# Will this change to a Trainium2 kernel pass its check?

The kernel runs 3 model parts in a row (siglip, confl, internlm) on the 8 cores of one Trainium2 chip. It is written with Tile and Bass and kept as a source tree under src/, which a build step joins into one file. The check builds it, runs it in the instruction-level simulator with the race detector on, and compares the outputs with a reference. The source before the change passes.

## The change

~~~diff
--- a/src/common/attention.py
+++ b/src/common/attention.py
@@ -1,5 +1,4 @@
 from concourse import mybir
-from src.common.warm import warm
 ALU = mybir.AluOpType
 ACT = mybir.ActivationFunctionType
 AX = mybir.AxisListType
@@ -58,14 +57,14 @@
 def out(nc, a, s, n, i, mix, bias, dh, rows):
     nc.vector.wait_ge(s.at_v, n + max(i, 3) + 1)
     nc.vector.tensor_scalar(mix(i % 2, i // 4), region(a, i, dh, rows), bias(i % 2), None, ALU.add).then_inc(s.at_x, 1)
-def run(nc, a, s, n, q, k, v, mix, bias, dh, rows, idle, between):
+def run(nc, a, s, n, q, k, v, mix, bias, dh, rows, fill, between):
     score(nc, a, s, n, 0, q, k)
     peak(nc, a, s, n, 0)
     power(nc, a, s, n, 0)
     for i in (1, 2):
         score(nc, a, s, n, i, q, k)
         peak(nc, a, s, n, i)
-    warm(nc, a, idle, PV[0][0])
+    fill()
     for i in range(COMBOS + 2):
         if i + 1 < COMBOS:
             power(nc, a, s, n, i + 1)
--- a/src/confl/attn.py
+++ b/src/confl/attn.py
@@ -1,9 +1,9 @@
 from src.common import attention, mlp, own
+from src.common.warm import warm
 from src.confl import chain, plan
 from src.confl.config import D, DH, W
 def run(nc, a, s, stream, n, outs, pieces, k0):
     nc.tensor.wait_ge(s.rot_dve, 7)
-    nc.tensor.wait_ge(s.rot_act, 4)
     rows = lambda hd: slice(64 * hd, 64 * hd + 64)
     q = lambda hd, t: a["qT"][:, hd, t * 128 : t * 128 + 128]
     k = lambda hd: a["kT"][:, 0, :]
@@ -11,8 +11,9 @@
     mix = lambda hd, h: a["mixT"][rows(hd), 0, h * 256 : h * 256 + 256]
     out = lambda h: project(nc, a, s, stream, h, outs, tuple(x + 2 * h * y for x, y in zip(pieces, (2, 1, 1))))
     half0 = out(0)
-    rest = lambda: nc.tensor.wait_ge(s.rot_dve, 8)
-    attention.run(nc, a, s, n, q, k, v, mix, lambda hd: 0.0, DH, 64, 5, {0: [rest], 8: half0[0:2], 9: half0[2:4]})
+    rest = lambda: (nc.tensor.wait_ge(s.rot_dve, 8), nc.tensor.wait_ge(s.rot_act, 4))
+    fill = lambda: warm(nc, a, 5, attention.PV[0][0])
+    attention.run(nc, a, s, n, q, k, v, mix, lambda hd: 0.0, DH, 64, fill, {0: [rest], 8: half0[0:2], 9: half0[2:4]})
     mlp.down(out(1), {})
     for h in range(2):
         own.seed(nc, a, s, h, k0, W)
--- a/src/siglip/attn.py
+++ b/src/siglip/attn.py
@@ -1,15 +1,22 @@
 from src.common import attention, mlp
-from src.siglip import chain, plan
+from src.siglip import chain, plan, qkv
 from src.siglip.config import D, DH
 def run(nc, a, s, stream):
     q = lambda hd, t: a["qT"][:, hd, t * 128 : t * 128 + 128]
     k = lambda hd: a["kT"][:, hd, :]
     v = lambda c, hd: a["V"][:, c, hd * DH : hd * DH + DH]
     mix = lambda hd, h: a["mixT"][0:DH, hd, h * 256 : h * 256 + 256]
-    for sem in (s.qk_dve, s.qk_act, s.v_act, s.v_dve):
+    for sem in (s.qk_dve, s.qk_act):
         nc.tensor.wait_ge(sem, 2)
+    def fill():
+        qkv.keys(nc, a, s, 1, (0, 1))
+        qkv.keep_q(nc, a, s, 1)
+        qkv.values(nc, a, s)
+    def rest():
+        for sem, n in ((s.qk_dve, 4), (s.v_act, 2), (s.v_dve, 2)):
+            nc.tensor.wait_ge(sem, n)
     half0 = project(nc, a, s, stream, 0)
-    attention.run(nc, a, s, 0, q, k, v, mix, lambda hd: a["qkvb"][0:DH, 4 + hd : 5 + hd], DH, 0, 5, {8: half0[0:3], 9: half0[3:6]})
+    attention.run(nc, a, s, 0, q, k, v, mix, lambda hd: a["qkvb"][0:DH, 4 + hd : 5 + hd], DH, 0, fill, {0: [rest], 8: half0[0:3], 9: half0[3:6]})
     mlp.down(project(nc, a, s, stream, 1), {})
     chain.loaded(nc, s, stream)
     chain.collect(nc, a, s, 0)
--- a/src/siglip/qkv.py
+++ b/src/siglip/qkv.py
@@ -6,6 +6,7 @@
 ALU = mybir.AluOpType
 ACT = mybir.ActivationFunctionType
 BANKS = (4, 7, 5, 6)
+V = (2, 6)
 def clear(nc, a, s):
     for n in ("sw_o", "qT", "kT", "mixT"):
         x = nc.gpsimd.memset(a[n][64:128, :, :], 0.0)
@@ -33,32 +34,35 @@
 def biases(nc, a, s, cols):
     nc.vector.wait_ge(s.fold_pe, 1)
     nc.vector.tensor_tensor(a["qkvb"][0:DH, :], a.f32(FOLD, 6)[0:DH, :], cols[0:DH, 0:6], ALU.add).then_inc(s.fold_dve, 1)
-def keys(nc, a, s, h):
+def keys(nc, a, s, h, parts):
     t, hall, w = nc.tensor, a[f"hall{h}"], a["sg_qkv"]
     t.wait_ge(s.gat[h], ARRIVE)
-    for g in range(4):
+    for g in parts:
         i, hd = g // 2, g % 2
         t.wait_ge(*((s.fold_w, 1), (s.fold_k, 1))[i])
         if g == 3 and h == 0:
             t.wait_ge(s.own_dve[1], 2)
+        if h and not i:
+            t.wait_ge(s.qk_dve, hd + 1)
         ps = a.f32(BANKS[g])[0:DH, h * 256 : h * 256 + 256]
         for c in range(K):
             x = t.matmul(ps, w[:, i, c, hd * DH : hd * DH + DH], tokens.half(hall, c), start=c == 0, stop=c == K - 1, skip_group_check=True)
         x.then_inc(s.qk_pe, 1)
-def keep(nc, a, s):
+def keep_q(nc, a, s, h):
+    nc.vector.wait_ge(s.zero, 2)
     nc.vector.wait_ge(s.fold_dve, 1)
-    for eng in (nc.vector, nc.scalar, nc.tensor):
-        eng.wait_ge(s.zero, 2)
-    for g in range(4):
-        i, hd = g // 2, g % 2
-        ps, b = a.f32(BANKS[g])[0:DH, :], a["qkvb"][0:DH, g : g + 1]
-        if i:
-            nc.scalar.wait_ge(s.fold_dve, 1)
-            nc.scalar.wait_ge(s.qk_pe, 5 + g)
-            nc.scalar.activation(a["kT"][0:DH, hd, :], ps, ACT.Identity, bias=b).then_inc(s.qk_act, 1)
-        else:
-            nc.vector.wait_ge(s.qk_pe, 5 + g)
-            nc.vector.tensor_scalar(a["qT"][0:DH, hd, :], ps, b, SCALE, ALU.add, ALU.mult).then_inc(s.qk_dve, 1)
+    cols = slice(h * 256, h * 256 + 256)
+    for hd in range(HEADS):
+        nc.vector.wait_ge(s.qk_pe, 6 * h + hd + 1)
+        ps, b = a.f32(BANKS[hd])[0:DH, cols], a["qkvb"][0:DH, hd : hd + 1]
+        nc.vector.tensor_scalar(a["qT"][0:DH, hd, cols], ps, b, SCALE, ALU.add, ALU.mult).then_inc(s.qk_dve, 1)
+def keep_k(nc, a, s):
+    nc.scalar.wait_ge(s.zero, 2)
+    nc.scalar.wait_ge(s.fold_dve, 1)
+    for hd in range(HEADS):
+        nc.scalar.wait_ge(s.qk_pe, 5 + hd)
+        ps, b = a.f32(BANKS[2 + hd])[0:DH, :], a["qkvb"][0:DH, 2 + hd : 3 + hd]
+        nc.scalar.activation(a["kT"][0:DH, hd, :], ps, ACT.Identity, bias=b).then_inc(s.qk_act, 1)
 def order(nc, a, s, h):
     eng, sem = ((nc.scalar, s.h1_act), (nc.vector, s.h1_dve))[h]
     out = a["h1"][:, :, h * 256 : h * 256 + 256].rearrange("p c (u r i) -> p c u r i", u=2, r=8)
@@ -68,10 +72,12 @@
 def values(nc, a, s):
     t, h1, w = nc.tensor, a["h1"], a["sg_qkv"]
     t.wait_ge(s.fold_w, 2)
-    t.wait_ge(s.fold_dve, 1)
+    t.wait_ge(s.qk_act, 2)
     for u in range(4):
-        ps = a.f32((u + 2) % 4, QKV)
+        ps = a.f32(V[u % 2], QKV)
         u % 2 or t.wait_ge(s.h1_dve if u else s.h1_act, 1)
+        if u > 1:
+            t.wait_ge((s.v_act, s.v_dve)[u % 2], 1)
         for c in range(K):
             x = t.matmul(ps, h1[:, c, u * 128 : u * 128 + 128], w[:, 2, c, :], start=c == 0, stop=c == K - 1)
         x.then_inc(s.v_pe, 1)
--- a/src/siglip/start.py
+++ b/src/siglip/start.py
@@ -18,10 +18,11 @@
     qkv.scale(nc, a, s, stream, 2)
     entry.residual(nc, a)
     qkv.biases(nc, a, s, cols)
-    for h in range(2):
-        qkv.keys(nc, a, s, h)
-        qkv.order(nc, a, s, h)
-        h or small()
-    qkv.keep(nc, a, s)
-    qkv.values(nc, a, s)
+    qkv.keys(nc, a, s, 0, range(4))
+    qkv.order(nc, a, s, 0)
+    small()
+    qkv.keep_q(nc, a, s, 0)
+    qkv.keys(nc, a, s, 1, (2, 3))
+    qkv.keep_k(nc, a, s)
+    qkv.order(nc, a, s, 1)
 
~~~

## Review

The diff moves siglip's second-half query, its query copy and the value products into the fill call inside attention.run, after three score steps. This look at the hunked file src/common/attention.py asks which PSUM banks the scores, the peaks and the PV products use, and which semaphores stand ahead of and behind the fill call.

~~~text
$ cat -n src/common/attention.py | sed -n '1,80p'
1	from concourse import mybir
2	from src.common.warm import warm
3	ALU = mybir.AluOpType
4	ACT = mybir.ActivationFunctionType
5	AX = mybir.AxisListType
6	COMBOS = 8
7	SCORES = (0, 1, 3)
8	PV = ((2, 2), (4, 7))
9	def score(nc, a, s, n, i, q, k):
10	    if n + i > 2:
11	        nc.tensor.wait_ge(s.at_e, n + i - 2)
12	    nc.tensor.matmul(a.f32(SCORES[i % 3]), q(i % 2, i // 2), k(i % 2), start=True, stop=True).then_inc(s.at_s, 1)
13	def peak(nc, a, s, n, i):
14	    nc.vector.wait_ge(s.at_s, n + i + 1)
15	    nc.vector.tensor_reduce(a["sm"][:, i % 4, 0:1], a.f32(SCORES[i % 3]), AX.X, ALU.max, negate=True).then_inc(s.at_m, 1)
16	def power(nc, a, s, n, i):
17	    sm = a["sm"][:, i % 4, :]
18	    nc.scalar.wait_ge(s.at_m, n + i + 1)
19	    if n + i > 2:
20	        nc.scalar.wait_ge(s.at_t, n + i - 2)
21	    nc.scalar.activation(a["P"][:, i % 3, :], a.f32(SCORES[i % 3]), ACT.Exp, bias=sm[:, 0:1], accum_out=sm[:, 1:2]).then_inc(s.at_e, 1)
22	def scale(nc, a, s, n, i):
23	    sm, last = a["sm"][:, i % 4, :], i == COMBOS - 1
24	    nc.vector.wait_ge(s.at_e, n + i + 1)
25	    nc.vector.reciprocal(sm[:, 2:3], sm[:, 1:2]).then_inc(s.at_r, 1)
26	    eng = nc.vector if last else nc.gpsimd
27	    if last:
28	        eng.drain()
29	        eng.wait_ge(s.at_p, n + i)
30	    else:
31	        eng.wait_ge(s.at_r, n + i + 1)
32	    if n + i > 2:
33	        eng.wait_ge(s.at_t, n + i - 2)
34	    eng.tensor_scalar(a["inverse"][:, i % 3, :], a["ident"][:, :], sm[:, 2:3], None, ALU.mult).then_inc(s.at_p, 1)
35	def turn(nc, a, s, n, i):
36	    t, P, ps = nc.tensor, a["P"][:, i % 3, :], a.f32(5 + i % 2)
37	    t.wait_ge(s.at_p, n + i + 1)
38	    if n + i > 1:
39	        t.wait_ge(s.at_c, n + i - 1)
40	    for c in range(4):
41	        x = t.matmul(ps[:, c * 128 : c * 128 + 128], P[:, c * 128 : c * 128 + 128], a["inverse"][:, i % 3, :], start=True, stop=True, skip_group_check=True)
42	    x.then_inc(s.at_t, 1)
43	def keep(nc, a, s, n, i):
44	    nc.scalar.wait_ge(s.at_t, n + i + 1)
45	    if n + i > 1:
46	        nc.scalar.wait_ge(s.at_v, n + i - 1)
47	    nc.scalar.copy(a["PT"][:, i % 2, :], a.f32(5 + i % 2)).then_inc(s.at_c, 1)
48	def region(a, i, dh, rows):
49	    lo, col = rows * (i % 2), 0 if rows or i // 4 else 256 * (i % 2)
50	    return a.bank[PV[i // 4][i % 2]][lo : lo + dh, col : col + 256]
51	def weigh(nc, a, s, n, i, v, dh, rows):
52	    nc.tensor.wait_ge(s.at_c, n + i + 1)
53	    c0 = (i // 2 % 2) * 128
54	    po = region(a, i, dh, rows)[:, c0 : c0 + 128]
55	    for c in range(4):
56	        x = nc.tensor.matmul(po, v(c, i % 2), a["PT"][:, i % 2, c * 128 : c * 128 + 128], start=c == 0, stop=c == 3, skip_group_check=True)
57	    x.then_inc(s.at_v, 1)
58	def out(nc, a, s, n, i, mix, bias, dh, rows):
59	    nc.vector.wait_ge(s.at_v, n + max(i, 3) + 1)
60	    nc.vector.tensor_scalar(mix(i % 2, i // 4), region(a, i, dh, rows), bias(i % 2), None, ALU.add).then_inc(s.at_x, 1)
61	def run(nc, a, s, n, q, k, v, mix, bias, dh, rows, idle, between):
62	    score(nc, a, s, n, 0, q, k)
63	    peak(nc, a, s, n, 0)
64	    power(nc, a, s, n, 0)
65	    for i in (1, 2):
66	        score(nc, a, s, n, i, q, k)
67	        peak(nc, a, s, n, i)
68	    warm(nc, a, idle, PV[0][0])
69	    for i in range(COMBOS + 2):
70	        if i + 1 < COMBOS:
71	            power(nc, a, s, n, i + 1)
72	        if i < COMBOS:
73	            scale(nc, a, s, n, i)
74	        if i == 6:
75	            for j in (2, 3):
76	                out(nc, a, s, n, j, mix, bias, dh, rows)
77	        if i + 3 < COMBOS:
78	            score(nc, a, s, n, i + 3, q, k)
79	            peak(nc, a, s, n, i + 3)
80	        if 0 < i <= COMBOS:
~~~

Scores use banks 0, 1 and 3 (line 7), PV banks 2, 4 and 7 (line 8), turn banks 5 and 6 (line 36); line 68 is where fill goes, after scores and peaks 0 to 2 and power 0, so V banks 2 and 6 meet PV and turn. Where does the rest of run, from line 80, place between[0] against turn and weigh?

~~~text
$ cat -n src/common/attention.py | sed -n '78,100p'
78	            score(nc, a, s, n, i + 3, q, k)
79	            peak(nc, a, s, n, i + 3)
80	        if 0 < i <= COMBOS:
81	            keep(nc, a, s, n, i - 1)
82	        if i > 1:
83	            weigh(nc, a, s, n, i - 2, v, dh, rows)
84	            if i > COMBOS - 1:
85	                out(nc, a, s, n, i - 2, mix, bias, dh, rows)
86	        if i < COMBOS:
87	            turn(nc, a, s, n, i)
88	        for step in between.get(i, ()):
89	            step()
~~~

This look at the file of the largest hunk, src/siglip/qkv.py, asks on which engines and banks the fold, the keys, the order copies and the values run, and what evacuates banks 2 and 6 and which semaphores those copies raise.

~~~text
$ cat -n src/siglip/qkv.py | sed -n '1,80p'
1	from concourse import mybir
2	from src.common import tokens
3	from src.common.exchange import ARRIVE
4	from src.siglip import plan
5	from src.siglip.config import DH, HEADS, K, QKV, SCALE
6	ALU = mybir.AluOpType
7	ACT = mybir.ActivationFunctionType
8	BANKS = (4, 7, 5, 6)
9	def clear(nc, a, s):
10	    for n in ("sw_o", "qT", "kT", "mixT"):
11	        x = nc.gpsimd.memset(a[n][64:128, :, :], 0.0)
12	        n in ("sw_o", "mixT") and x.then_inc(s.zero, 1)
13	FOLD = 3
14	def fold(nc, a, s, stream, part):
15	    t, w, ps, bias = nc.tensor, a["sw_qkv"], a.f32(FOLD, 6), a["biasA"]
16	    t.wait_ge(s.col_dve, 1)
17	    t.wait_ge(*stream.at(plan.WQ + part))
18	    for hd in range(HEADS):
19	        out = ps[0:DH, 2 * part + hd : 2 * part + hd + 1]
20	        for c in range(K):
21	            x = t.matmul(out, w[:, part, c, hd * DH : hd * DH + DH], bias[:, c : c + 1], start=c == 0, stop=c == K - 1, skip_group_check=True)
22	    part == 2 and x.then_inc(s.fold_pe, 1)
23	def scale(nc, a, s, stream, i):
24	    nc.vector.wait_ge(*stream.at(plan.WQ + i))
25	    gain = a["gainA"][:, :].unsqueeze(2).broadcast_to([128, K, QKV])
26	    nc.vector.tensor_tensor(a["sg_qkv"][:, i, :, :], a["sw_qkv"][:, i, :, :], gain, ALU.mult).then_inc(s.fold_w, 1)
27	def scale_k(nc, a, s, stream):
28	    nc.scalar.wait_ge(s.col_dve, 1)
29	    nc.scalar.wait_ge(*stream.at(plan.WK))
30	    for c in range(K):
31	        x = nc.scalar.activation(a["sg_qkv"][:, 1, c, :], a["sw_qkv"][:, 1, c, :], ACT.Copy, scale=a["gainA"][:, c : c + 1])
32	    x.then_inc(s.fold_k, 1)
33	def biases(nc, a, s, cols):
34	    nc.vector.wait_ge(s.fold_pe, 1)
35	    nc.vector.tensor_tensor(a["qkvb"][0:DH, :], a.f32(FOLD, 6)[0:DH, :], cols[0:DH, 0:6], ALU.add).then_inc(s.fold_dve, 1)
36	def keys(nc, a, s, h):
37	    t, hall, w = nc.tensor, a[f"hall{h}"], a["sg_qkv"]
38	    t.wait_ge(s.gat[h], ARRIVE)
39	    for g in range(4):
40	        i, hd = g // 2, g % 2
41	        t.wait_ge(*((s.fold_w, 1), (s.fold_k, 1))[i])
42	        if g == 3 and h == 0:
43	            t.wait_ge(s.own_dve[1], 2)
44	        ps = a.f32(BANKS[g])[0:DH, h * 256 : h * 256 + 256]
45	        for c in range(K):
46	            x = t.matmul(ps, w[:, i, c, hd * DH : hd * DH + DH], tokens.half(hall, c), start=c == 0, stop=c == K - 1, skip_group_check=True)
47	        x.then_inc(s.qk_pe, 1)
48	def keep(nc, a, s):
49	    nc.vector.wait_ge(s.fold_dve, 1)
50	    for eng in (nc.vector, nc.scalar, nc.tensor):
51	        eng.wait_ge(s.zero, 2)
52	    for g in range(4):
53	        i, hd = g // 2, g % 2
54	        ps, b = a.f32(BANKS[g])[0:DH, :], a["qkvb"][0:DH, g : g + 1]
55	        if i:
56	            nc.scalar.wait_ge(s.fold_dve, 1)
57	            nc.scalar.wait_ge(s.qk_pe, 5 + g)
58	            nc.scalar.activation(a["kT"][0:DH, hd, :], ps, ACT.Identity, bias=b).then_inc(s.qk_act, 1)
59	        else:
60	            nc.vector.wait_ge(s.qk_pe, 5 + g)
61	            nc.vector.tensor_scalar(a["qT"][0:DH, hd, :], ps, b, SCALE, ALU.add, ALU.mult).then_inc(s.qk_dve, 1)
62	def order(nc, a, s, h):
63	    eng, sem = ((nc.scalar, s.h1_act), (nc.vector, s.h1_dve))[h]
64	    out = a["h1"][:, :, h * 256 : h * 256 + 256].rearrange("p c (u r i) -> p c u r i", u=2, r=8)
65	    src = a[f"hall{h}"][:, :, :].rearrange("p r (c u i) -> p c u r i", u=2, i=16)
66	    eng.wait_ge(s.gat[h], ARRIVE)
67	    (eng.tensor_copy if h else eng.copy)(out, src).then_inc(sem, 1)
68	def values(nc, a, s):
69	    t, h1, w = nc.tensor, a["h1"], a["sg_qkv"]
70	    t.wait_ge(s.fold_w, 2)
71	    t.wait_ge(s.fold_dve, 1)
72	    for u in range(4):
73	        ps = a.f32((u + 2) % 4, QKV)
74	        u % 2 or t.wait_ge(s.h1_dve if u else s.h1_act, 1)
75	        for c in range(K):
76	            x = t.matmul(ps, h1[:, c, u * 128 : u * 128 + 128], w[:, 2, c, :], start=c == 0, stop=c == K - 1)
77	        x.then_inc(s.v_pe, 1)
78	        eng, sem = ((nc.scalar, s.v_act), (nc.vector, s.v_dve))[u % 2]
79	        eng.wait_ge(s.v_pe, u + 1)
80	        (eng.tensor_copy if u % 2 else eng.copy)(a["V"][:, u, 0:QKV], ps).then_inc(sem, 1)
~~~

src/common/attention.py lines 88 to 89 run between[0] after turn 0 and before score 4, keep 0 and weigh 0; qkv.py lines 68 to 80 show scalar and vector evacuating V. Open hazards: P or sm sharing bytes with hall1, h1 or sg_qkv, banks 0, 1 and 2, and counts. Which lines of src name hall, the attention tiles and the moved semaphores?

~~~text
$ grep -rnE 'hall|"(P|PT|sm|inverse|h1|V|qT|kT|mixT|sg_qkv|qkvb)"|s\.(qk_|v_act|v_dve|v_pe|h1_|rot_act|zero)' src
src/internlm/mix.py:36:    exchange.gather(nc, s, a["hall0"][:, :, 0:256], a["mixI"][:, :, :].rearrange("p g b -> p (g b)"), s.gat[0])
src/internlm/mix.py:46:        x = t.matmul(ps, a["hall0"][:, r, g * 128 : g * 128 + 128], a["iw_o"][:, k, :], start=False, stop=k == 15, skip_group_check=True)
src/internlm/spread.py:26:    exchange.gather(nc, s, a["hall1"][:, :, 0:256], a["hsend1"][:, 0:256], s.gat[1])
src/internlm/qkv.py:31:            x = t.matmul(a.bank[bank][:, lo : lo + B], w, tokens.tile(a["hall1"], c, 1), start=c == 0, stop=c == K - 1)
src/common/tokens.py:1:def half(hall, c):
src/common/tokens.py:2:    return hall[:, :, c * 32 : c * 32 + 32].rearrange("p r (u i) -> p u r i", u=2)
src/common/tokens.py:3:def tile(hall, c, u):
src/common/tokens.py:4:    return hall[:, :, c * 32 + u * 16 : c * 32 + u * 16 + 16]
src/common/mlp.py:6:    t, hall, hid = nc.tensor, a[f"hall{h}"], a[f"hid{h}"]
src/common/mlp.py:15:            i = t.matmul(ps[0:rows, :], w(c, m), tokens.half(hall, c), start=c == 0, stop=c == K - 1)
src/common/plan.py:19:                ("vecC", F, 128, 64), ("taps", F, 128, 17), ("brow", BF, 4, 8, 288), ("qkvb", F, 128, 6))
src/common/plan.py:28:    yield chain(22528, 55296, *both("hall", 128, 8, 288), *both("part", 128, 2, 1152), *both("recv", 128, 2, 1152), *both("hid", 128, 5, 256))
src/common/plan.py:30:    yield chain(31744, 40960, ("h1", BF, 128, 9, 512))
src/common/plan.py:33:    yield chain(55296, 67776, ("qT", BF, 128, 2, 512), ("kT", BF, 128, 2, 512), ("V", BF, 128, 4, 144), ("P", BF, 128, 3, 512),
src/common/plan.py:34:                ("PT", BF, 128, 2, 512), ("mixT", BF, 128, 2, 512), ("sm", F, 128, 4, 4))
src/common/plan.py:40:    yield chain(68288, 70336, ("inverse", BF, 128, 3, 128))
src/common/plan.py:55:    yield chain(191968, 208352, ("rowT", BF, 1, 2048), ("sg_qkv", BF, 128, 3, 9, 144))
src/common/own.py:74:    exchange.gather(nc, s, a[f"hall{h}"][:, :, 0:W], a[f"hsend{h}"][:, 0:W], s.gat[h])
src/common/attention.py:15:    nc.vector.tensor_reduce(a["sm"][:, i % 4, 0:1], a.f32(SCORES[i % 3]), AX.X, ALU.max, negate=True).then_inc(s.at_m, 1)
src/common/attention.py:17:    sm = a["sm"][:, i % 4, :]
src/common/attention.py:21:    nc.scalar.activation(a["P"][:, i % 3, :], a.f32(SCORES[i % 3]), ACT.Exp, bias=sm[:, 0:1], accum_out=sm[:, 1:2]).then_inc(s.at_e, 1)
src/common/attention.py:23:    sm, last = a["sm"][:, i % 4, :], i == COMBOS - 1
src/common/attention.py:34:    eng.tensor_scalar(a["inverse"][:, i % 3, :], a["ident"][:, :], sm[:, 2:3], None, ALU.mult).then_inc(s.at_p, 1)
src/common/attention.py:36:    t, P, ps = nc.tensor, a["P"][:, i % 3, :], a.f32(5 + i % 2)
src/common/attention.py:41:        x = t.matmul(ps[:, c * 128 : c * 128 + 128], P[:, c * 128 : c * 128 + 128], a["inverse"][:, i % 3, :], start=True, stop=True, skip_group_check=True)
src/common/attention.py:47:    nc.scalar.copy(a["PT"][:, i % 2, :], a.f32(5 + i % 2)).then_inc(s.at_c, 1)
src/common/attention.py:56:        x = nc.tensor.matmul(po, v(c, i % 2), a["PT"][:, i % 2, c * 128 : c * 128 + 128], start=c == 0, stop=c == 3, skip_group_check=True)
src/confl/attn.py:6:    nc.tensor.wait_ge(s.rot_act, 4)
src/confl/attn.py:8:    q = lambda hd, t: a["qT"][:, hd, t * 128 : t * 128 + 128]
src/confl/attn.py:9:    k = lambda hd: a["kT"][:, 0, :]
src/confl/attn.py:10:    v = lambda c, hd: a["V"][:, c, hd * DH : hd * DH + DH]
src/confl/attn.py:11:    mix = lambda hd, h: a["mixT"][rows(hd), 0, h * 256 : h * 256 + 256]
src/confl/attn.py:21:    lhs = lambda m, u: a["mixT"][:, 0, h * 256 + u * 128 : h * 256 + u * 128 + 128]
src/confl/conv.py:13:    t, hall, w = nc.tensor, a[f"hall{h}"], a["cw_pw1"]
src/confl/conv.py:18:            x = t.matmul(a.f32(GLU[h][i], 256), w[:, i, c, :], tokens.half(hall, c), start=c == 0, stop=c == K - 1)
src/confl/conv.py:62:            nc.scalar.activation(a["mixT"][:, 0, h * 256 : h * 256 + 256], a.b16(2 + h, 256), ACT.Silu, bias=vec("b_dw"), scale=vec("g_dw")).then_inc(s.cv_act, 1)
src/confl/conv.py:64:    lhs = lambda m, u: a["mixT"][:, 0, h * 256 + u * 128 : h * 256 + u * 128 + 128]
src/confl/qkv.py:12:    t, v, hall, w = nc.tensor, nc.vector, a[f"hall{h}"], a["cw_qkv"]
src/confl/qkv.py:17:            t.wait_ge(*((s.rot_dve, 1), (s.rot_dve, 2), (s.rot_act, 1))[i])
src/confl/qkv.py:19:            x = t.matmul(a.f32(ACC[i], 256), w[:, i, c, :], tokens.half(hall, c), start=c == 0, stop=c == K - 1)
(77 lines in all)
~~~

From the diff's calls to attention.run, warm, keys and keep, this look asks which files in src call them, and where rot_dve and the memory layout are defined.

~~~text
$ grep -rnE 'attention\.|warm|qkv\.(keys|keep|values|order|fold|clear)|rot_dve|SemaphoreHandle|alloc|\bP\b.*\bPT\b' src
src/schedule.py:8:from src.common.warm import table, warm
src/schedule.py:31:    warm(nc, a, 5, 4)
src/schedule.py:35:    warm(nc, a, 4, 4)
src/schedule.py:38:    warm(nc, a, 7, 4)
src/schedule.py:43:    cqkv.clear(nc, a, s)
src/schedule.py:49:    warm(nc, a, 3, 4)
src/schedule.py:69:    warm(nc, a, 4, 5)
src/schedule.py:87:    warm(nc, a, 5, 2)
src/schedule.py:89:    warm(nc, a, 4, 2)
src/schedule.py:111:    warm(nc, a, 5, 2)
src/schedule.py:115:        iqkv.fold(nc, a, s, stream, C(f"ilm_g{t}"), t)
src/schedule.py:136:    warm(nc, a, 20, 0)
src/internlm/mix.py:3:from src.common.warm import warm
src/internlm/mix.py:42:    warm(nc, a, 10, 1)
src/common/warm.py:1:def warm(nc, a, n, bank):
src/common/arena.py:9:        slab = nc.alloc_sbuf_tensor("arena", [128, nbytes], mybir.dt.uint8)
src/common/arena.py:12:        self.bank = [nc.alloc_psum_tensor(f"bank{i}", [128, 512], F32) for i in range(BANKS)]
src/common/arena.py:18:            self.t[name] = self.nc.alloc_sbuf_tensor_at(name, shape, dtype, offset=self.base + offset)
src/common/stream.py:4:        self.ring, self.place = [tc.alloc_semaphore(f"load{i}") for i in range(RING)], {}
src/common/attention.py:2:from src.common.warm import warm
src/common/attention.py:68:    warm(nc, a, idle, PV[0][0])
src/common/sems.py:4:v_act v_dve res_pe h1_act h1_dve vec_in cst_dve vec_pe vec_dve rot_pe rot_dve
src/common/sems.py:13:            setattr(self, n, tc.alloc_semaphore(n))
src/common/sems.py:15:            setattr(self, n, [tc.alloc_semaphore(f"{n}{h}") for h in range(2)])
src/common/sems.py:17:            setattr(self, n, tc.alloc_semaphore(n, fresh=True))
src/confl/attn.py:5:    nc.tensor.wait_ge(s.rot_dve, 7)
src/confl/attn.py:14:    rest = lambda: nc.tensor.wait_ge(s.rot_dve, 8)
src/confl/attn.py:15:    attention.run(nc, a, s, n, q, k, v, mix, lambda hd: 0.0, DH, 64, 5, {0: [rest], 8: half0[0:2], 9: half0[2:4]})
src/confl/qkv.py:17:            t.wait_ge(*((s.rot_dve, 1), (s.rot_dve, 2), (s.rot_act, 1))[i])
src/confl/qkv.py:24:            v.tensor_scalar(raw[:, cols], a.f32(ACC[i], 256), vec("b_k" if i else "b_q"), 1.0 if i else SCALE, ALU.add, ALU.mult).then_inc(s.rot_dve, 1)
src/confl/qkv.py:30:        t.wait_ge(s.rot_dve, 4 * h + (ORDER[h].index(i) + 1))
src/confl/qkv.py:58:            v.tensor_tensor(dst[:, 0, cols], raw[:, cols], t1, ALU.add).then_inc(s.rot_dve, 1)
src/confl/qkv.py:61:            v.tensor_tensor(dst[64:128, 1, cols], raw[64:128, cols], t1[64:128, :], ALU.add).then_inc(s.rot_dve, 1)
src/siglip/start.py:12:    qkv.clear(nc, a, s)
src/siglip/start.py:15:        qkv.fold(nc, a, s, stream, part)
src/siglip/start.py:22:        qkv.keys(nc, a, s, h)
src/siglip/start.py:23:        qkv.order(nc, a, s, h)
src/siglip/start.py:25:    qkv.keep(nc, a, s)
src/siglip/start.py:26:    qkv.values(nc, a, s)
src/siglip/attn.py:12:    attention.run(nc, a, s, 0, q, k, v, mix, lambda hd: a["qkvb"][0:DH, 4 + hd : 5 + hd], DH, 0, 5, {8: half0[0:3], 9: half0[3:6]})
~~~

The search showed src/common/plan.py lines 28, 30, 33, 40 and 55 placing hall, h1, the attention tiles and sg_qkv, with 37 of its 77 lines hidden; the second search showed rot_dve in src/confl/qkv.py between lines 17 and 61. In confl/qkv.py, what do rot_act 1 to 4 and rot_dve 7 and 8 write?

~~~text
$ cat -n src/confl/qkv.py | sed -n '1,75p'
1	from concourse import mybir
2	from src.common import mlp, tokens
3	from src.common.exchange import ARRIVE
4	from src.confl import plan
5	from src.confl.config import K, SCALE
6	ALU = mybir.AluOpType
7	ACT = mybir.ActivationFunctionType
8	ACC, SWAP, VT = (0, 1, 4), (7, 2), 3
9	ORDER = ((0, 1), (1, 0))
10	SWAPPED = (3, 5)
11	def project(nc, a, s, stream, h, arrived, vec):
12	    t, v, hall, w = nc.tensor, nc.vector, a[f"hall{h}"], a["cw_qkv"]
13	    cols = slice(h * 256, h * 256 + 256)
14	    def part(i, n):
15	        t.wait_ge(*stream.at(plan.WQ + i))
16	        if h:
17	            t.wait_ge(*((s.rot_dve, 1), (s.rot_dve, 2), (s.rot_act, 1))[i])
18	        for c in range(K):
19	            x = t.matmul(a.f32(ACC[i], 256), w[:, i, c, :], tokens.half(hall, c), start=c == 0, stop=c == K - 1)
20	        x.then_inc(s.rot_pe, 1)
21	        if i < 2:
22	            v.wait_ge(s.rot_pe, 6 * h + n)
23	            raw = a["qraw"] if i == 0 else a["kraw"]
24	            v.tensor_scalar(raw[:, cols], a.f32(ACC[i], 256), vec("b_k" if i else "b_q"), 1.0 if i else SCALE, ALU.add, ALU.mult).then_inc(s.rot_dve, 1)
25	        else:
26	            nc.scalar.wait_ge(s.rot_pe, 6 * h + n)
27	            nc.scalar.activation(a["vraw"][:, h, :], a.f32(ACC[2], 256), ACT.Identity, bias=vec("b_v")).then_inc(s.rot_act, 1)
28	    def swap(i):
29	        mlp.free(nc, s, SWAP[i])
30	        t.wait_ge(s.rot_dve, 4 * h + (ORDER[h].index(i) + 1))
31	        t.matmul(a.f32(SWAP[i], 256), a["swap"][:, :], (a["qraw"], a["kraw"])[i][:, cols], start=True, stop=True).then_inc(s.rot_pe, 1)
32	    t.wait_ge(s.gat[h], ARRIVE * arrived)
33	    first, second = ORDER[h]
34	    part(first, 1)
35	    part(second, 2)
36	    swap(first)
37	    part(2, 4)
38	    swap(second)
39	    mlp.free(nc, s, VT)
40	    t.wait_ge(s.rot_act, 2 * h + 1)
41	    for u in range(2):
42	        x = t.transpose(a.b16(VT, 256)[:, u * 128 : u * 128 + 128], a["vraw"][:, h, u * 128 : u * 128 + 128], a["ident"][:, :])
43	    x.then_inc(s.rot_pe, 1)
44	def clear(nc, a, s):
45	    nc.vector.wait_ge(s.at_s, 8)
46	    nc.vector.memset(a["qT"][64:128, 0, :], 0.0)
47	    nc.vector.memset(a["qT"][0:64, 1, :], 0.0)
48	def rotate(nc, a, s, h):
49	    v, cols = nc.vector, slice(h * 256, h * 256 + 256)
50	    for n, i in enumerate(ORDER[h]):
51	        raw, dst = ((a["qraw"], a["qT"]), (a["kraw"], a["kT"]))[i]
52	        t1 = a["rt"][:, i, :]
53	        v.wait_ge(s.rot_pe, 6 * h + SWAPPED[n])
54	        v.tensor_tensor(t1, a.f32(SWAP[i], 256), a["sinT"][:, cols], ALU.mult)
55	        v.tensor_tensor(raw[:, cols], raw[:, cols], a["cosT"][:, cols], ALU.mult)
56	        v.drain()
57	        if i:
58	            v.tensor_tensor(dst[:, 0, cols], raw[:, cols], t1, ALU.add).then_inc(s.rot_dve, 1)
59	        else:
60	            v.tensor_tensor(dst[0:64, 0, cols], raw[0:64, cols], t1[0:64, :], ALU.add)
61	            v.tensor_tensor(dst[64:128, 1, cols], raw[64:128, cols], t1[64:128, :], ALU.add).then_inc(s.rot_dve, 1)
62	    nc.scalar.wait_ge(s.rot_pe, 6 * h + 6)
63	    nc.scalar.copy(a["V"][:, 2 * h : 2 * h + 2, 0:128], a.b16(VT, 256).rearrange("p (u e) -> p u e", u=2)).then_inc(s.rot_act, 1)
~~~

The lines of src/common/plan.py seen so far gave start and end bytes without all the tiles that may overlap them. This look asks which tiles share the bytes of hall1, h1, sg_qkv, P, sm and V.

~~~text
$ cat -n src/common/plan.py | sed -n '1,65p'
1	from concourse import mybir
2	BF, F = mybir.dt.bfloat16, mybir.dt.float32
3	SLAB = 208896
4	def chain(o, end, *items):
5	    out = {}
6	    for name, dtype, *shape in items:
7	        n = 4 if dtype == F else 2
8	        for s in shape[1:]:
9	            n *= s
10	        out[name] = (o, shape, dtype)
11	        o += -(-n // 32) * 32
12	    assert o <= end, (items[0][0], o, end)
13	    return out
14	def constants():
15	    yield chain(0, 2176, ("ident", BF, 128, 128), ("sel", BF, 128, 2, 32), ("gsum", F, 128, 128), ("selg", BF, 4, 128),
16	                ("perm", BF, 128, 128), ("fold", F, 128, 32), ("ident32", F, 128, 128), ("junk", F, 128, 8), ("ones", F, 128, 1))
17	    yield chain(208352, 208896, ("ones1", F, 1, 128), ("eps", F, 1, 2, 2))
18	    yield chain(2176, 11072, ("biasA", BF, 128, 9), ("gainA", F, 128, 9), ("vecS", F, 128, 64),
19	                ("vecC", F, 128, 64), ("taps", F, 128, 17), ("brow", BF, 4, 8, 288), ("qkvb", F, 128, 6))
20	def owner():
21	    both = lambda name, dtype, n: ((name + "0", dtype, 128, n), (name + "1", dtype, 128, n))
22	    yield chain(11072, 22528, ("xown", F, 128, 2, 288), *both("xn", BF, 288), *both("tmp", F, 288),
23	                *both("hsend", BF, 288), ("st", F, 128, 2, 6), ("mv", F, 128, 2, 2), ("tot", F, 128, 2, 4), ("nw", F, 128, 2, 8),
24	                *both("y0_", BF, 288), *both("y1_", BF, 256), ("y2", BF, 128, 256),
25	                ("selh", BF, 128, 2, 32), ("selgh", BF, 4, 128))
26	def exchange():
27	    both = lambda name, *shape: ((name + "0", BF, *shape), (name + "1", BF, *shape))
28	    yield chain(22528, 55296, *both("hall", 128, 8, 288), *both("part", 128, 2, 1152), *both("recv", 128, 2, 1152), *both("hid", 128, 5, 256))
29	    yield chain(50176, 55296, ("y2all", BF, 128, 8, 256))
30	    yield chain(31744, 40960, ("h1", BF, 128, 9, 512))
31	    yield chain(50176, 55296, ("x64", BF, 64, 1152))
32	def scratch():
33	    yield chain(55296, 67776, ("qT", BF, 128, 2, 512), ("kT", BF, 128, 2, 512), ("V", BF, 128, 4, 144), ("P", BF, 128, 3, 512),
34	                ("PT", BF, 128, 2, 512), ("mixT", BF, 128, 2, 512), ("sm", F, 128, 4, 4))
35	    yield chain(55296, 67776, ("rowS", BF, 1, 5632))
36	    yield chain(67776, 86272, ("cs", BF, 128, 2, 4, 32), ("cexp", BF, 128, 8, 128), ("cosT", BF, 128, 512), ("sinT", BF, 128, 512),
37	                ("swap", BF, 128, 128), ("diag", BF, 128, 15, 128), ("uT", BF, 128, 526), ("qraw", BF, 128, 512), ("kraw", BF, 128, 512),
38	                ("vraw", BF, 128, 2, 256), ("rt", F, 128, 2, 256), ("sig", F, 128, 2, 256), ("cst", F, 128, 4, 6), ("cmv", F, 128, 4, 2),
39	                ("csq", F, 128, 2, 4), ("ctot", F, 128, 2, 4), ("cstall", F, 128, 8, 8), ("cn", BF, 128, 4, 128))
40	    yield chain(68288, 70336, ("inverse", BF, 128, 3, 128))
41	    yield chain(67776, 86272, ("it1", F, 128, 256), ("it2", F, 128, 128), ("rot", F, 128, 128), ("prod", F, 128, 256), ("vT", BF, 128, 128),
42	                ("vN", BF, 128, 128), ("qI", BF, 128, 128, 2), ("sT", F, 128, 256), ("im", F, 128, 4), ("isum", F, 128, 8),
43	                ("iP", F, 128, 2, 128), ("iPb", BF, 128, 2, 128), ("idiag", BF, 128, 2, 128), ("iPT", BF, 128, 128, 2), ("mixI", BF, 128, 2, 128), ("y2o", BF, 128, 256))
44	def weights():
45	    yield chain(86272, 94464, ("normS", BF, 128, 2, 288), ("normL", BF, 128, 10, 256))
46	    yield chain(94880, 128480, ("sw_qkv", BF, 128, 3, 9, 144), ("sw_o", BF, 128, 2, 1152), ("sw_up", BF, 128, 9, 538), ("sw_down", BF, 128, 5, 1152))
47	    yield chain(94464, 102656, ("v0", BF, 128, 32, 128))
48	    yield chain(102656, 110848, ("v1", BF, 128, 32, 128))
49	    yield chain(112096, 128480, ("v2", BF, 128, 32, 128), ("v3", BF, 128, 32, 128))
50	    yield chain(128480, 175584, ("cw_f1up", BF, 128, 8, 512), ("cw_f1down", BF, 128, 4, 1024), ("cw_qkv", BF, 128, 3, 8, 128), ("cw_o", BF, 128, 1, 1024),
51	                ("cw_pw1", BF, 128, 2, 8, 128), ("cw_pw2", BF, 128, 1, 1024), ("cw_f2up", BF, 128, 8, 512), ("cw_f2down", BF, 128, 4, 1024))
52	    yield chain(128480, 144864, ("iw_q", BF, 128, 16, 256), ("iw_k", BF, 128, 16, 128), ("iw_v", BF, 128, 16, 128))
53	    yield chain(144864, 153056, ("iw_o", BF, 128, 16, 256))
54	    yield chain(175584, SLAB, ("kTc", BF, 128, 128, 128))
55	    yield chain(191968, 208352, ("rowT", BF, 1, 2048), ("sg_qkv", BF, 128, 3, 9, 144))
56	    yield chain(175584, 191968, ("rowC", BF, 1, 4096))
57	def tables():
58	    for part in (constants, owner, exchange, scratch, weights):
59	        yield from part()
~~~

The lines of src/siglip/start.py printed so far, 12, 15, 22, 23, 25 and 26, show the call order but not small nor the arguments of entry. This look asks where the entry and small stand before scores 0 to 2 enter banks 0, 1 and 3.

~~~text
$ cat -n src/siglip/start.py | sed -n '1,40p'
1	from src.common import own
2	from src.siglip import entry, qkv
3	from src.siglip.config import W
4	def run(nc, a, s, stream, cols, finish, small):
5	    for h in range(2):
6	        entry.statistics(nc, a, s, h)
7	    for h in range(2):
8	        own.average(nc, a, s, h, -1)
9	    for h in range(2):
10	        entry.settle(nc, a, s, h)
11	        own.launch(nc, a, s, h, -1, W, h == 0)
12	    qkv.clear(nc, a, s)
13	    qkv.scale_k(nc, a, s, stream)
14	    for part in range(3):
15	        qkv.fold(nc, a, s, stream, part)
16	    qkv.scale(nc, a, s, stream, 0)
17	    finish()
18	    qkv.scale(nc, a, s, stream, 2)
19	    entry.residual(nc, a)
20	    qkv.biases(nc, a, s, cols)
21	    for h in range(2):
22	        qkv.keys(nc, a, s, h)
23	        qkv.order(nc, a, s, h)
24	        h or small()
25	    qkv.keep(nc, a, s)
26	    qkv.values(nc, a, s)
~~~

src/schedule.py appeared in the search with warm calls between lines 31 and 136, and with the call of cqkv.clear at line 43. This look asks what stands between confl qkv and confl attention.

~~~text
$ cat -n src/schedule.py | sed -n '18,90p'
18	ACT = mybir.ActivationFunctionType
19	BF = mybir.dt.bfloat16
20	def blocks(nc, a, s, stream, vs, vc, full):
21	    S, C = (lambda n: a["vecS"][:, vs.col[n] :]), (lambda n: a["vecC"][:, vc.col[n] :])
22	    C1 = lambda n: C(n)[:, 0:1]
23	    key = lambda c: keys.chunk(nc, a, s, stream, c, (4, 7))
24	    got = lambda h, k, factor, seeded=False: chain.collect(nc, a, s, h, k, factor, seeded)
25	    take = lambda h: chain.handover(nc, a, s, h, 1, 288)
26	    go = lambda h, k, n: chain.settle(nc, a, s, h, k, n)
27	    out = lambda h, k: own.launch(nc, a, s, h, k, 256)
28	    keep = lambda h, k: own.save(nc, a, s, h, k, 256)
29	    sattn.run(nc, a, s, stream)
30	    table(nc, a, ACT.Gelu_apprx_tanh, 0)
31	    warm(nc, a, 5, 4)
32	    schain.settle(nc, a, s, 0)
33	    own.launch(nc, a, s, 0, 0, 288)
34	    schain.collect(nc, a, s, 1)
35	    warm(nc, a, 4, 4)
36	    schain.settle(nc, a, s, 1)
37	    own.launch(nc, a, s, 1, 0, 288)
38	    warm(nc, a, 7, 4)
39	    up_bias = a["vecS"][:, vs.col["b_up"] : vs.col["b_up"] + 4], S("b_up_t")
40	    sff.up(nc, a, s, stream, 0, up_bias, {})
41	    tables.loaded(nc, s, stream)
42	    tables.expand(nc, a, s, stream, a["taps"])
43	    cqkv.clear(nc, a, s)
44	    sff.down(nc, a, s, stream, 0, {})
45	    sff.up(nc, a, s, stream, 1, up_bias, {3: lambda: take(0), 4: lambda: go(0, 1, 0)})
46	    sff.down(nc, a, s, stream, 1, {1: lambda: out(0, 1)})
47	    table(nc, a, ACT.Silu, 1)
48	    tables.turn(nc, a, s)
49	    warm(nc, a, 3, 4)
50	    up1 = lambda h, hooks: ff.up(nc, a, s, stream, h, "f1", 10 + 4 * h, 3, C("b_f1up"), cplan.F1UP, hooks)
51	    down1 = lambda h, hooks: ff.down(nc, a, s, stream, h, "f1", 10 + 4 * h, (24 + 4 * h, 20 + 4 * h, 4), cplan.F1DOWN, hooks)
52	    up1(0, {2: lambda: take(1), 3: lambda: go(1, 1, 0)})
53	    down1(0, {0: lambda: out(1, 1)})
54	    nc.tensor.wait_ge(s.tab_dve, 3)
55	    key(0)
56	    nc.tensor.wait_ge(s.up_act, 14)
57	    up1(1, {2: lambda: got(0, 2, 0.5), 3: lambda: go(0, 2, 1)})
58	    down1(1, {})
59	    nc.gpsimd.wait_ge(s.sct[1][1], ARRIVE * 3)
60	    out(0, 2)
61	    own.seed(nc, a, s, 1, 2, 256)
62	    key(1)
63	    got(1, 2, 0.5, True)
64	    go(1, 2, 1)
65	    nc.tensor.wait_ge(s.kt_act, 4)
66	    cqkv.project(nc, a, s, stream, 0, 4, C1)
67	    out(1, 2)
68	    cqkv.rotate(nc, a, s, 0)
69	    warm(nc, a, 4, 5)
70	    cqkv.project(nc, a, s, stream, 1, 4, C1)
71	    table(nc, a, ACT.Exp, 2)
72	    cqkv.rotate(nc, a, s, 1)
73	    keep(1, 2)
74	    outputs.send(nc, s, s.yout0, *((full[0], a[f"y0_{h}"][:, :], h) for h in range(2)))
75	    attn.run(nc, a, s, stream, 8, 4, (32, 28, 4), 3)
76	    table(nc, a, ACT.Sigmoid, 3)
77	    go(0, 3, 2)
78	    out(0, 3)
79	    key(2)
80	    keep(0, 3)
81	    got(1, 3, 1.0, True)
82	    go(1, 3, 2)
83	    out(1, 3)
84	    keep(1, 3)
85	    for b in range(4):
86	        mlp.free(nc, s, b)
87	    warm(nc, a, 5, 2)
88	    conv.glu(nc, a, s, stream, 0, 5, C1)
89	    warm(nc, a, 4, 2)
90	    conv.glu(nc, a, s, stream, 1, 5, C1)
~~~

Plan.py puts h1 (31744) past hall1 and P inside 55296 to 67776, clear of both; start.py leaves small's banks unseen. In confl/qkv.py line 63 copies V from bank 3 (VT, line 8) and raises rot_act 4; score 2 writes bank 3 before rest. Does a tensor wait, in table, save or send or another one, stand between schedule.py lines 71 and 75?

~~~text
$ grep -rnE 'nc\.tensor\.wait_ge|s\.rot_act|s\.at_e|def (table|send|save|warm)|s\.rot_dve, [78]' src
src/prologue.py:23:    nc.tensor.wait_ge(s.con_dve, 1)
src/prologue.py:75:    nc.tensor.wait_ge(s.col_dve, 1)
src/schedule.py:54:    nc.tensor.wait_ge(s.tab_dve, 3)
src/schedule.py:56:    nc.tensor.wait_ge(s.up_act, 14)
src/schedule.py:65:    nc.tensor.wait_ge(s.kt_act, 4)
src/schedule.py:92:    nc.tensor.wait_ge(s.kt_act, 6)
src/schedule.py:99:    nc.tensor.wait_ge(s.kt_act, 10)
src/schedule.py:103:    nc.tensor.wait_ge(s.cv_dve, 4)
src/internlm/mix.py:9:    nc.tensor.wait_ge(s.il_dve, 1)
src/internlm/spread.py:12:    nc.tensor.wait_ge(s.il_sq, 1)
src/internlm/spread.py:13:    nc.tensor.wait_ge(s.own_dve[1], own_done)
src/internlm/scores.py:57:    nc.tensor.wait_ge(s.il_dve, 5)
src/common/warm.py:1:def warm(nc, a, n, bank):
src/common/warm.py:5:def table(nc, a, func, i):
src/common/outputs.py:10:def send(nc, s, sem, *parts):
src/common/outputs.py:19:def send_columns(nc, s, every, src, sem):
src/common/mlp.py:24:        nc.tensor.wait_ge(*s.pieces.pop(bank))
src/common/plan.py:57:def tables():
src/common/own.py:51:    nc.tensor.wait_ge(s.own_dve[h], 2 * k + 3)
src/common/own.py:69:def save(nc, a, s, h, k, W):
src/common/attention.py:11:        nc.tensor.wait_ge(s.at_e, n + i - 2)
src/common/attention.py:21:    nc.scalar.activation(a["P"][:, i % 3, :], a.f32(SCORES[i % 3]), ACT.Exp, bias=sm[:, 0:1], accum_out=sm[:, 1:2]).then_inc(s.at_e, 1)
src/common/attention.py:24:    nc.vector.wait_ge(s.at_e, n + i + 1)
src/common/attention.py:52:    nc.tensor.wait_ge(s.at_c, n + i + 1)
src/confl/tables.py:34:        nc.tensor.wait_ge(*stream.at(i))
src/confl/attn.py:5:    nc.tensor.wait_ge(s.rot_dve, 7)
src/confl/attn.py:6:    nc.tensor.wait_ge(s.rot_act, 4)
src/confl/attn.py:14:    rest = lambda: nc.tensor.wait_ge(s.rot_dve, 8)
src/confl/conv.py:58:        nc.tensor.wait_ge(s.cv_dve, n + 1)
src/confl/qkv.py:17:            t.wait_ge(*((s.rot_dve, 1), (s.rot_dve, 2), (s.rot_act, 1))[i])
src/confl/qkv.py:27:            nc.scalar.activation(a["vraw"][:, h, :], a.f32(ACC[2], 256), ACT.Identity, bias=vec("b_v")).then_inc(s.rot_act, 1)
src/confl/qkv.py:40:    t.wait_ge(s.rot_act, 2 * h + 1)
src/confl/qkv.py:63:    nc.scalar.copy(a["V"][:, 2 * h : 2 * h + 2, 0:128], a.b16(VT, 256).rearrange("p (u e) -> p u e", u=2)).then_inc(s.rot_act, 1)
src/siglip/ff.py:13:    nc.tensor.wait_ge(*stream.at(plan.DOWN_T))
src/siglip/chain.py:6:        nc.tensor.wait_ge(*stream.at(load))
src/siglip/attn.py:10:        nc.tensor.wait_ge(sem, 2)
src/siglip/entry.py:11:    nc.tensor.wait_ge(s.res_in[h], 32)
~~~

The grep showed tensor waits on rot_act at confl/qkv.py lines 17 and 40 and confl/attn.py line 6 alone; it listed save and send as definitions without bodies. The call keep(1, 2) of schedule.py line 73 runs own.save at src/common/own.py line 69. Do own.py's save, average and launch place a tensor wait or use banks 0, 1 or 3?

~~~text
$ cat -n src/common/own.py | sed -n '18,82p'
18	def seed(nc, a, s, h, k, W):
19	    t, ps, direct = nc.tensor, a.f32(BANK + h, W), k in DIRECT[h]
20	    t.wait_ge(s.own_dve[h], 2 * k + 2)
21	    t.wait_ge(s.own_act[h], sum(j < k for j in DIRECT[h]))
22	    if direct:
23	        t.matmul(ps, a["ident32"][:, :], a["xown"][:, h, 0:W], start=True, stop=False, skip_group_check=True)
24	    epsilon(nc, a, h, k, not direct)
25	    t.matmul(ps, ones(a, h, k)[1][:, :], a["brow"][:, BIAS[k], 0:W], start=False, stop=False, skip_group_check=True)
26	def total(nc, a, s, h, k, W):
27	    t, ps, recv, sel = nc.tensor, a.f32(BANK + h, W), a[f"recv{h}"], ones(a, h, k)[0]
28	    for u in range(2):
29	        t.wait_ge(s.sct[h][u], ARRIVE * (k + 1))
30	        for g in range(4):
31	            i = t.matmul(ps[32 * g : 32 * g + 32, :], sel[:, u, :], recv[:, u, g * W : g * W + W], start=False, stop=u == 1, skip_group_check=True)
32	    i.then_inc(s.own_pe[h], 1)
33	def add(nc, a, s, h, k, W, factor):
34	    v, x = nc.vector, a["xown"][:, h, 0:W]
35	    v.drain()
36	    v.wait_ge(s.own_pe[h], 2 * k + 2)
37	    if k not in DIRECT[h]:
38	        v.scalar_tensor_tensor(x, a.f32(BANK + h, W), factor, x, ALU.mult, ALU.add)
39	        v.drain()
40	def update(nc, a, s, h, k, W, factor=1.0):
41	    add(nc, a, s, h, k, W, factor)
42	    rows(nc, a, s, h, place(a, h, k, W))
43	def rows(nc, a, s, h, x):
44	    v, st, mv = nc.vector, a["st"][:, h, :], a["mv"][:, h, :]
45	    v.bn_stats(st, x)
46	    v.drain()
47	    v.bn_aggr(mv, st)
48	    v.drain()
49	    v.scalar_tensor_tensor(mv[:, 1:2], mv[:, 0:1], mv[:, 0:1], mv[:, 1:2], ALU.mult, ALU.add).then_inc(s.own_dve[h], 1)
50	def average(nc, a, s, h, k):
51	    nc.tensor.wait_ge(s.own_dve[h], 2 * k + 3)
52	    nc.tensor.matmul(stat(a, h), a["gsum"][:, :], a["mv"][:, h, :], start=False, stop=True, skip_group_check=True).then_inc(s.own_pe[h], 1)
53	def moments(nc, a, s, h, k):
54	    v, ps, tot = nc.vector, stat(a, h), a["tot"][:, h, :]
55	    v.wait_ge(s.own_pe[h], 2 * k + 3)
56	    v.tensor_scalar(tot[:, 2:3], ps[:, 0:1], ps[:, 0:1], ps[:, 1:2], ALU.mult, ALU.subtract)
57	    return ps[:, 0:1], rsqrt1(v, tot[:, 2:3], a["nw"][:, h, :])
58	def normalize(nc, a, s, h, k, W, gain, bias):
59	    v, xn, tmp = nc.vector, a[f"xn{h}"][:, 0:W], a[f"tmp{h}"][:, 0:W]
60	    mean, r = moments(nc, a, s, h, k)
61	    v.scalar_tensor_tensor(tmp, place(a, h, k, W), mean, gain, ALU.subtract, ALU.mult)
62	    v.drain()
63	    v.scalar_tensor_tensor(xn, tmp, r, bias, ALU.mult, ALU.add)
64	    turn(nc, a, s, h, W)
65	def turn(nc, a, s, h, W):
66	    v, xn, K = nc.vector, a[f"xn{h}"][:, 0:W], W // 32
67	    v.drain()
68	    v.transpose(a[f"hsend{h}"][:, 0:W].rearrange("p (c t) -> p c t", c=K), xn.rearrange("p (q c) -> p c q", c=K)).then_inc(s.own_dve[h], 1)
69	def save(nc, a, s, h, k, W):
70	    nc.scalar.wait_ge(s.own_dve[h], 2 * k + 4)
71	    nc.scalar.copy(a["xown"][:, h, 0:W], place(a, h, k, W)).then_inc(s.own_act[h], 1)
72	def launch(nc, a, s, h, k, W, hold=True):
73	    nc.gpsimd.wait_ge(s.own_dve[h], 2 * k + 4)
74	    exchange.gather(nc, s, a[f"hall{h}"][:, :, 0:W], a[f"hsend{h}"][:, 0:W], s.gat[h])
75	    if hold:
76	        nc.gpsimd.wait_ge(s.gat[h], ARRIVE * (k + 2))
~~~

Lines 50 to 76 of own.py put save on the scalar engine and launch on gpsimd; neither has a tensor wait or a bank 3 access, save for place, which was not shown. That leaves bank 3 in confl unguarded so far. The siglip side stays open: who uses banks 0, 1, 2 and 6 before the first scores, and what is small?

~~~text
$ grep -rnE 'small|BANK\b|BANK =|f32\([0-36]\b|b16\([0-36]\b|bank\[[0-36]\]|def (stat|place)|(siglip|start|sstart)\.run' src
src/prologue.py:30:def small(nc, a, s, stream, ins, rows):
src/schedule.py:163:        start.run(nc, a, s, stream, a["vecS"][:, vs.col["b_q"] :], lambda: prologue.columns(nc, a, s, vs, vt, vc),
src/schedule.py:164:                  lambda: prologue.small(nc, a, s, stream, ins, norms[:, :]))
src/internlm/mix.py:10:    nc.tensor.matmul(a.f32(6, 256), a["perm"][:, :], a["y1_1"][:, :], start=True, stop=True).then_inc(s.y2_pe, 1)
src/internlm/mix.py:12:    nc.scalar.copy(a["y2"][:, :], a.f32(6, 256)).then_inc(s.y2_act, 1)
src/internlm/spread.py:6:BANK = 6
src/internlm/spread.py:14:    nc.tensor.matmul(a.f32(BANK, 1), a["gsum"][:, :], a["mv"][:, 1, 0:1], start=True, stop=True).then_inc(s.il_pe, 1)
src/internlm/spread.py:18:    v.tensor_scalar(tot[:, 1:2], a.f32(BANK, 1), -1.0 / 256, -EPS, ALU.mult, ALU.add)
src/internlm/scores.py:8:    t, ps = nc.tensor, a.f32(2, 256)
src/internlm/scores.py:22:    t.transpose(a.b16(6, B), a["vT"][:, :], a["ident"][:, :]).then_inc(s.il_pe, 1)
src/internlm/scores.py:24:    nc.scalar.copy(a["vN"][:, :], a.b16(6, B)).then_inc(s.il_act, 1)
src/internlm/scores.py:27:        x = t.transpose(a.f32(3, 256)[:, g * 128 : g * 128 + 128], a["sT"][:, g * 128 : g * 128 + 128], a["ident32"][:, :])
src/internlm/scores.py:31:    return a.bank[1][:, 256:258]
src/internlm/scores.py:33:    v, sc = a.f32(3, 256).rearrange("p (g s) -> p g s", g=2), nc.scalar
src/internlm/qkv.py:48:    turn(nc, a, by_group(a.f32(0, 2 * B)), by_group(a["it1"][:, :]), q).then_inc(s.il_dve, 1)
src/internlm/qkv.py:50:    turn(nc, a, a.f32(1, B), a["it2"][:, 0:B], a["rot"][:, :])
src/common/arena.py:13:    def place(self, table):
src/common/own.py:6:BANK = 5
src/common/own.py:10:def place(a, h, k, W):
src/common/own.py:11:    return a.f32(BANK + h, W) if k in DIRECT[h] else a["xown"][:, h, 0:W]
src/common/own.py:14:def stat(a, h):
src/common/own.py:15:    return a.bank[BANK + h][:, 500:502]
src/common/own.py:19:    t, ps, direct = nc.tensor, a.f32(BANK + h, W), k in DIRECT[h]
src/common/own.py:27:    t, ps, recv, sel = nc.tensor, a.f32(BANK + h, W), a[f"recv{h}"], ones(a, h, k)[0]
src/common/own.py:38:        v.scalar_tensor_tensor(x, a.f32(BANK + h, W), factor, x, ALU.mult, ALU.add)
src/confl/chain.py:9:    v, t, x, y, ps = nc.vector, nc.tensor, a["xown"][:, h, :], a[f"y0_{h}"], a.f32(own.BANK + h, Ws)
src/confl/conv.py:59:        nc.tensor.transpose(a.b16(2 + h, 256)[:, (t % 2) * 128 : (t % 2) * 128 + 128], a["cn"][:, t, :], a["ident"][:, :]).then_inc(s.cv_tr, 1)
src/confl/conv.py:62:            nc.scalar.activation(a["mixT"][:, 0, h * 256 : h * 256 + 256], a.b16(2 + h, 256), ACT.Silu, bias=vec("b_dw"), scale=vec("g_dw")).then_inc(s.cv_act, 1)
src/build.py:181:    def place(name):
src/siglip/start.py:4:def run(nc, a, s, stream, cols, finish, small):
src/siglip/start.py:24:        h or small()
src/siglip/entry.py:9:def statistics(nc, a, s, h):
~~~

The last lines place small at src/prologue.py line 30 and columns in schedule.py line 163; their banks were not shown, so earlier users of banks 0, 1 and 2 in siglip stay open. The V copy from bank 3 in confl is the hazard that the lines decide. Does the check report that pair?

## Verdict

1. The change delays siglip's second query half and V products, and moves confl's tensor wait rot_act 4 into rest.
2. Siglip banks: K in 5 and 6 is drained before values by qk_act 2; V in 2 and 6 is drained by v_act 2 and v_dve 2 at rest, before turn 1 (bank 6) and weigh 0 (bank 2). Scores 0 to 3 read query columns 0 to 255; score 4 follows qk_dve 4.
3. Siglip counts: qk_pe gives 1, 2 for early queries, 5, 6 for finished keys, 7, 8 for late queries, as the keeps wait. By plan.py lines 28 to 34, h1 and hall1 lie apart from P. The zeroing reaches tensor through the vector and scalar waits. Bank use in prologue.columns and small stays open.
4. Confl: qkv.py line 63 has scalar copy V from bank 3 (VT, line 8), raising rot_act 4. Score 2 writes bank 3 (attention.py lines 7 and 12), and run calls it before rest, which comes after turn 0 (lines 86 to 89).
5. Old attn.py line 6 held tensor for that copy. Now rot_dve 7 covers the vector key rotation, whose own wait there is rot_pe 9, not a scalar count; at_e 8 is siglip's final exponential. The tensor waits listed on rot_act elsewhere ask 1 and 3.
6. Nothing read orders the scalar read of bank 3 before score 2's write. This weighs most: data race.

Forecast: data race.

## The check

~~~text
tile_stack_siglip_confl_internlm.py: 41 modules, 1560 lines
E   concourse.bass_interp.WorkerRaceCondition: Worker process crashed during simulation: 1 (exit code 1), 2 (exit code 1), 3 (exit code 1), 4 (exit code 1), 5 (exit code 1), 6 (exit code 1), 7 (exit code 1), 8 (exit code 1)
E   Worker 1 raised bass_rust.PsumBankConflict: PSUM bank conflict (core 0): Activation READ(bank3) and the earlier PE WRITE(bank3) both use PSUM bank 3, partitions 0-31, and nothing orders them: the earlier instruction is PE instruction #803 and engine Activation is only synchronized with PE instructions through #800. Two engines may not access one 2048-byte PSUM bank within the same 32-partition quadrant at the same time, reads included and whether or not their bytes overlap (here partitions 0-127 on PE and 0-127 on Activation): the bank is one single-ported RAM per partition and the hardware does not arbitrate. On trn2 the NEFF runs to completion and NRT reports TRAINIUM_NC_ERROR_TYPE_PSUM_COLLISION (NRT_EXEC_COMPLETED_WITH_ERR, code 1004), a colliding read can return corrupted data and a colliding Activation or DVE write is mostly dropped; measured for every pairing of a PE write, an Activation read or write and a DVE read or write in one block, clean across quadrants and across banks. Order the two with a semaphore wait, or put them on different banks. (neuron-cc's scheduler fen
E   Prior Instruction I-2426 :  PE Matmult wait:S[at_e]>=8 out=[dt.float32@bank3_set:[[512, 128], [1, 512]]] in=[dt.bfloat16@timed_kernel/kT_142_set:[[1024, 128], [1, 512]], dt.bfloat16@timed_kernel/qT_141_set+128:[[1024, 128], [1, 128]]] start_tensor_calc=True stop_tensor_calc=True tile_size=(128, 128) tile_position=(0, 0)  update:S[at_s]++1 layer=timed_kernel
E   Current Instruction I-2024 : ACT TensorCopy wait:S[rot_pe]>=12 out=[dt.bfloat16@timed_kernel/V_143_set+288:[[576, 128], [144, 2], [1, 128]]] in=[dt.bfloat16@bank3_set:[[1024, 128], [1, 256]]]  update:S[rot_act]++1 layer=timed_kernel
E   Prior WRITE AP: PhysicalAccessPattern(ap=[[512, 128], [1, 512]], offset=0, dtype=dt.float32, dynamic_ap_info=None, memref='bank3', memsetref='bank3_set', shape_register=None, bass_ap=None)
E   Current READ AP: PhysicalAccessPattern(ap=[[1024, 128], [1, 256]], offset=0, dtype=dt.bfloat16, dynamic_ap_info=None, memref='bank3', memsetref='bank3_set', shape_register=None, bass_ap=None)
E   Prior Instruction Traceback:
E     File "test_sim_stack_siglip_confl_internlm.py", line 1161, in test_tile_stack_siglip_confl_internlm
E       _rtest()
E     File "test_sim_stack_siglip_confl_internlm.py", line 867, in test_tile_stack_siglip_confl_internlm
E       _ret = tile_stack_siglip_confl_internlm_kernel(tc, ins, outs)
E     File "src/main.py:6, in tile_stack_siglip_confl_internlm_kernel
E       schedule__run(tc, ins, outs)
E     File "src/schedule.py:166, in schedule__run
E       schedule__blocks(nc, a, s, stream, vs, vc, full)
E     File "src/schedule.py:75, in schedule__blocks
E       confl_attn__run(nc, a, s, stream, 8, 4, (32, 28, 4), 3)
E     File "src/confl/attn.py:16, in confl_attn__run
E       common_attention__run(nc, a, s, n, q, k, v, mix, lambda hd: 0.0, confl_config__DH, 64, fill, {0: [rest], 8: half0[0:2], 9: half0[2:4]})
E     File "src/common/attention.py:65, in common_attention__run
E       common_attention__score(nc, a, s, n, i, q, k)
E     File "src/common/attention.py:11, in common_attention__score
E       nc.tensor.matmul(a.f32(common_attention__SCORES[i % 3]), q(i % 2, i // 2), k(i % 2), start=True, stop=True).then_inc(s.at_s, 1)
E   Current Instruction Traceback:
E     File "test_sim_stack_siglip_confl_internlm.py", line 1161, in test_tile_stack_siglip_confl_internlm
E       _rtest()
E     File "test_sim_stack_siglip_confl_internlm.py", line 867, in test_tile_stack_siglip_confl_internlm
E       _ret = tile_stack_siglip_confl_internlm_kernel(tc, ins, outs)
E     File "src/main.py:6, in tile_stack_siglip_confl_internlm_kernel
E       schedule__run(tc, ins, outs)
E     File "src/schedule.py:166, in schedule__run
E       schedule__blocks(nc, a, s, stream, vs, vc, full)
E     File "src/schedule.py:72, in schedule__blocks
E       confl_qkv__rotate(nc, a, s, 1)
E     File "src/confl/qkv.py:63, in confl_qkv__rotate
E       nc.scalar.copy(a["V"][:, 2 * h : 2 * h + 2, 0:128], a.b16(confl_qkv__VT, 256).rearrange("p (u e) -> p u e", u=2)).then_inc(s.rot_act, 1)
E   (The other workers' errors are in this exception's `raised`, and on stderr.)
1 failed
~~~

## Finding the cause

The run answered with a race on bank 3: score 2 (attention.py line 65) writes while the V copy of confl/qkv.py line 63 reads, PE #803 against an order known through #800. The siglip banks of the prologue were still open. Do the other seven workers in check.log raise the same pair, or another one?

~~~text
$ grep -rnE 'Worker [1-8] raised|Conflict:|RaceCondition:|SemaphoreRace:|Mismatch' check.log
478:E   concourse.bass_interp.WorkerRaceCondition: Worker process crashed during simulation: 1 (exit code 1), 2 (exit code 1), 3 (exit code 1), 4 (exit code 1), 5 (exit code 1), 6 (exit code 1), 7 (exit code 1), 8 (exit code 1)
479:E   Worker 1 raised bass_rust.PsumBankConflict: PSUM bank conflict (core 0): Activation READ(bank3) and the earlier PE WRITE(bank3) both use PSUM bank 3, partitions 0-31, and nothing orders them: the earlier instruction is PE instruction #803 and engine Activation is only synchronized with PE instructions through #
~~~

All eight workers crashed; the one message printed, worker 1's, names this pair in bank 3, and the search printed no other conflict. Score 2 therefore needs rot_act 4 ahead of it, while scores 0 and 1 may run early. What are the exact lines of the changed src/confl/attn.py, and which waits stand ahead of attention.run there?

~~~text
$ cat -n src/confl/attn.py | sed -n '1,35p'
1	from src.common import attention, mlp, own
2	from src.common.warm import warm
3	from src.confl import chain, plan
4	from src.confl.config import D, DH, W
5	def run(nc, a, s, stream, n, outs, pieces, k0):
6	    nc.tensor.wait_ge(s.rot_dve, 7)
7	    rows = lambda hd: slice(64 * hd, 64 * hd + 64)
8	    q = lambda hd, t: a["qT"][:, hd, t * 128 : t * 128 + 128]
9	    k = lambda hd: a["kT"][:, 0, :]
10	    v = lambda c, hd: a["V"][:, c, hd * DH : hd * DH + DH]
11	    mix = lambda hd, h: a["mixT"][rows(hd), 0, h * 256 : h * 256 + 256]
12	    out = lambda h: project(nc, a, s, stream, h, outs, tuple(x + 2 * h * y for x, y in zip(pieces, (2, 1, 1))))
13	    half0 = out(0)
14	    rest = lambda: (nc.tensor.wait_ge(s.rot_dve, 8), nc.tensor.wait_ge(s.rot_act, 4))
15	    fill = lambda: warm(nc, a, 5, attention.PV[0][0])
16	    attention.run(nc, a, s, n, q, k, v, mix, lambda hd: 0.0, DH, 64, fill, {0: [rest], 8: half0[0:2], 9: half0[2:4]})
17	    mlp.down(out(1), {})
18	    for h in range(2):
19	        own.seed(nc, a, s, h, k0, W)
20	    chain.collect(nc, a, s, 0, k0, 1.0, True)
21	def project(nc, a, s, stream, h, outs, pieces):
22	    lhs = lambda m, u: a["mixT"][:, 0, h * 256 + u * 128 : h * 256 + u * 128 + 128]
23	    return mlp.steps(nc, a, s, h, pieces, D, lhs, [128], a["cw_o"], [(s.at_x, outs + 2 * h + 2)], stream.at(plan.WO), (1, 3), banks=(2, 3, 0, 1))
~~~

Line 14 holds rot_act 4 inside rest, listed under key 0 of between in line 16, and line 6 asks rot_dve 7. A step ahead of score 2 could carry the wait and leave rot_dve 8 in rest. How do the loop lines around scores 1 and 2 stand in the changed src/common/attention.py?

~~~text
$ cat -n src/common/attention.py | sed -n '56,90p'
56	    x.then_inc(s.at_v, 1)
57	def out(nc, a, s, n, i, mix, bias, dh, rows):
58	    nc.vector.wait_ge(s.at_v, n + max(i, 3) + 1)
59	    nc.vector.tensor_scalar(mix(i % 2, i // 4), region(a, i, dh, rows), bias(i % 2), None, ALU.add).then_inc(s.at_x, 1)
60	def run(nc, a, s, n, q, k, v, mix, bias, dh, rows, fill, between):
61	    score(nc, a, s, n, 0, q, k)
62	    peak(nc, a, s, n, 0)
63	    power(nc, a, s, n, 0)
64	    for i in (1, 2):
65	        score(nc, a, s, n, i, q, k)
66	        peak(nc, a, s, n, i)
67	    fill()
68	    for i in range(COMBOS + 2):
69	        if i + 1 < COMBOS:
70	            power(nc, a, s, n, i + 1)
71	        if i < COMBOS:
72	            scale(nc, a, s, n, i)
73	        if i == 6:
74	            for j in (2, 3):
75	                out(nc, a, s, n, j, mix, bias, dh, rows)
76	        if i + 3 < COMBOS:
77	            score(nc, a, s, n, i + 3, q, k)
78	            peak(nc, a, s, n, i + 3)
79	        if 0 < i <= COMBOS:
80	            keep(nc, a, s, n, i - 1)
81	        if i > 1:
82	            weigh(nc, a, s, n, i - 2, v, dh, rows)
83	            if i > COMBOS - 1:
84	                out(nc, a, s, n, i - 2, mix, bias, dh, rows)
85	        if i < COMBOS:
86	            turn(nc, a, s, n, i)
87	        for step in between.get(i, ()):
88	            step()
~~~

The loop at attention.py lines 64 to 66 issues scores 1 and 2, and line 87 first runs a step of between after turn 0. A step of key -1 ahead of score 2 would carry rot_act 4, with rot_dve 8 left in rest and siglip's call unchanged. Does the check pass with that order, siglip's unread prologue banks included?

The message names bank 3: PE's score matmul (attention.py line 65, waiting only at_e 8) against the scalar copy of V (confl/qkv.py line 63, waiting rot_pe 12, raising rot_act). VT is bank 3, and SCORES puts score 2 in bank 3. For n = 8 and i = 2 the wait asks 8 + 2 - 2 = 8 on at_e, a count that siglip's eight exponentials already reach, so it does not order the copy. The change deleted the tensor wait on rot_act 4 ahead of attention.run in confl/attn.py and put it into rest, which runs after turn 0, later than score 2. All eight workers crashed, and worker 1's printed message names this pair. Scores 0 and 1 use banks 0 and 1, which rot_dve 7 covers.

~~~diff
--- a/src/common/attention.py
+++ b/src/common/attention.py
@@ -62,6 +62,8 @@
     peak(nc, a, s, n, 0)
     power(nc, a, s, n, 0)
     for i in (1, 2):
+        for step in between.get(i - 3, ()):
+            step()
         score(nc, a, s, n, i, q, k)
         peak(nc, a, s, n, i)
     fill()
--- a/src/confl/attn.py
+++ b/src/confl/attn.py
@@ -11,9 +11,10 @@
     mix = lambda hd, h: a["mixT"][rows(hd), 0, h * 256 : h * 256 + 256]
     out = lambda h: project(nc, a, s, stream, h, outs, tuple(x + 2 * h * y for x, y in zip(pieces, (2, 1, 1))))
     half0 = out(0)
-    rest = lambda: (nc.tensor.wait_ge(s.rot_dve, 8), nc.tensor.wait_ge(s.rot_act, 4))
+    kept = lambda: nc.tensor.wait_ge(s.rot_act, 4)
+    rest = lambda: nc.tensor.wait_ge(s.rot_dve, 8)
     fill = lambda: warm(nc, a, 5, attention.PV[0][0])
-    attention.run(nc, a, s, n, q, k, v, mix, lambda hd: 0.0, DH, 64, fill, {0: [rest], 8: half0[0:2], 9: half0[2:4]})
+    attention.run(nc, a, s, n, q, k, v, mix, lambda hd: 0.0, DH, 64, fill, {-1: [kept], 0: [rest], 8: half0[0:2], 9: half0[2:4]})
     mlp.down(out(1), {})
     for h in range(2):
         own.seed(nc, a, s, h, k0, W)
~~~

The check likely passes: score 2 then waits for the V copy out of bank 3, scores 0 and 1 still start early, and the copy depends on transposes already ahead on PE, so no cycle arises. A remaining risk is wrong values from siglip's new order.

~~~text
tile_stack_siglip_confl_internlm.py: 41 modules, 1563 lines
Relative error of output 0 in the simulator: 3.650e-03
Relative error of output 1 in the simulator: 4.978e-03
Relative error of output 2 in the simulator: 6.420e-03
1 passed
~~~

The fix was run again with one part left out at a time (lines of the changed kernel):
- src/common/attention.py:65: needed; without it: E   concourse.bass_interp.WorkerRaceCondition: Worker process crashed during simulation: 1 (exit code 1), 2 (exit code 1), 3 (exit code 1), 4 (exit code 1), 5 (exit code 1), 6 (exit code 1), 7 (exit c
- src/confl/attn.py:14: needed; without it: E   NameError: name 'kept' is not defined
- src/confl/attn.py:16: needed; without it: E   concourse.bass_interp.WorkerRaceCondition: Worker process crashed during simulation: 1 (exit code 1), 2 (exit code 1), 3 (exit code 1), 4 (exit code 1), 5 (exit code 1), 6 (exit code 1), 7 (exit c

## Why

In confl, the second scalar copy of V (src/confl/qkv.py line 63) reads bank 3 and raises rot_act to 4; score 2 (src/common/attention.py) writes bank 3. The change moved the tensor wait on rot_act 4 into rest, which runs after turn 0 and so after score 2. The wait printed on score 2, at_e 8, is already met by siglip's eight exponentials. All eight workers crashed, and worker 1's message names this pair. With the wait directly ahead of score 2 and siglip's hunks untouched, the check passed; leaving out attention.py line 65 or confl/attn.py line 16 brought back a WorkerRaceCondition, printed without its pair.

Read before the verdict: src/common/attention.py:1-80, src/common/attention.py:78-100, src/siglip/qkv.py:1-80, src/confl/qkv.py:1-75, src/common/plan.py:1-65, src/siglip/start.py:1-40, src/schedule.py:18-90, src/common/own.py:18-82.
